# Will this change to a Trainium2 kernel pass its check?

The kernel runs 3 model parts in a row (tinystar, lstm, stablelm) on the 8 cores of one Trainium2 chip. It is written with Tile and Bass and kept as a source tree under src/, which a build step joins into one file. The check builds it, runs it in the instruction-level simulator with the race detector on, and compares the outputs with a reference. The source before the change passes.

## The change

~~~diff
--- a/src/common/consts.py
+++ b/src/common/consts.py
@@ -2,7 +2,7 @@
 from src.common.order import Section
 from src.common.types import BF16, F32, P, Act, Alu
 class Consts:
-    def __init__(self, lanes, arena, first):
+    def __init__(self, lanes, arena, first, rows):
         nc = lanes.nc
         region = arena.region("const")
         self.ident = region.take("ident", [P, P], BF16)
@@ -24,10 +24,12 @@
             n = s.dve.mark(nc.vector.memset(self.minus_half[:], -0.5))
             s.act.wait(s.dve, n)
             self.table(s, Act.Exp)
+            for t in rows:
+                s.dve.mark(nc.vector.memset(t[:], 0.0))
             s.dve.wait(s.pool, made)
             s.dve.mark(nc.vector.tensor_copy(self.ident[:], ident32[:]))
             s.done(s.pool, count, ident32)
-            s.done(s.dve, self.ident, self.ones, self.minus_half, ident32)
+            s.done(s.dve, self.ident, self.ones, self.minus_half, ident32, *rows)
     def load_core(self, s):
         return s.load(self.loaded, self.core[:], self.count[:, bass.ds(self.pid, 1)], self.core, self.count)
     def table(self, s, function):
--- a/src/duet.py
+++ b/src/duet.py
@@ -65,13 +65,13 @@
         return (
             (self.second_drive, self.pump(3), self.drive(1, low), self.turn(4)),
             (self.drive(1, high), self.own_inputs, self.columns, self.pump(3), self.drive(2, low), self.turn(2), self.decode.prepare),
-            (self.product(0), self.drive(2, (2,)), self.first_rows, self.pump(2), self.drive(2, (3,)), self.turned_rows(0), self.turn(4)),
+            (self.product(0), self.drive(2, (2,)), self.first_rows, self.drive(2, (3,)), self.turned_rows(0), self.turn(4)),
             (self.pump(3), self.drive(3, low + high), self.turn(2)),
-            (self.own_columns, self.pump(3), self.qkv(0), self.qkv(1), self.rotate),
+            (self.own_columns, self.pump(4), self.qkv(0), self.qkv(1), self.rotate),
             (self.pump(3), self.queries, self.product(1), self.scores(0), self.turned_rows(1), self.rows(0)),
-            (self.pump(3), self.product(2), self.scores(1), self.scores(2), self.rows(1), self.weigh(0), self.weigh(1), self.rows(2), self.spread(0), self.spread(1)),
+            (self.pump(4), self.product(2), self.scores(1), self.scores(2), self.rows(1), self.weigh(0), self.weigh(1), self.rows(2), self.spread(0), self.spread(1)),
             (self.pump(4), self.scores(3), self.rows(3), self.weigh(2), self.weigh(3), self.qkv(2), self.mixed(0), self.mixed(1), self.spread(2),
-             self.taken(0), self.spread(3), self.finished(0), self.mixed(2), self.mixed(3)),
+             self.taken(0), self.finished(0), self.spread(3), self.mixed(2), self.mixed(3)),
         )
     def sends(self):
         ls, sl, gather = self.ls, self.sl, self.exchange.gather
@@ -95,18 +95,18 @@
             else:
                 steps.run(lanes, arena, c, ls, n, self.exchange, pieces, sends)
         with Section(lanes, "mix") as s:
+            self.product(3)(s)
             self.taken(1)(s)
             self.finished(1)(s)
             self.turned_rows(2)(s)
         for half in range(2):
             self.exchange.gather(sl.mixall[half][:].rearrange("p r u b -> p r (u b)"), sl.mixt[half][:].rearrange("p u b -> p (u b)"))
-        output.run(lanes, arena, sl, 0)
         with Section(lanes, "rows") as s:
-            self.product(3)(s)
             self.turned_rows(3)(s)
             s.sp.wait(s.act, s.act.n)
         self.exchange.to_first(*(outputs.rows(ls, i) for i in range(2, 4)))
-        output.run(lanes, arena, sl, 1)
+        for half in range(2):
+            output.run(lanes, arena, sl, half)
         outputs.store_tokens()
         for i in range(1, 4):
             outputs.store_rows(i)
--- a/src/schedule.py
+++ b/src/schedule.py
@@ -41,13 +41,13 @@
     stream = Stream(lanes)
     def first(s, c):
         tinystar_load.first(s, ins, c, ts, lanes.dma())
-    c = Consts(lanes, arena, first)
+    c = Consts(lanes, arena, first, (*ts.rows, ls.b_in, sl.bias))
     outputs = Outputs(nc, outs, c.pid)
     stream.add(all_loads(ins, c, ts, ls, sl))
     keys, vectors = Keys(sl), [lanes.dma() for _ in range(2)]
     buffers = [*(t[:] for t in (*ts.kvall, *ts.htx, ts.partx, *ls.xt, *ls.state, sl.x, *sl.mixall, *sl.y2all)), *outputs.buffers()]
     with Exchange(tc, SENDS, buffers) as exchange:
         hand_over = lambda s, ready: lstm_start.turned(s, arena, c, ls, ready)
-        tinystar.run(lanes, arena, c, ts, stream, exchange, ins, vectors, (ls.b_in, sl.bias), ls.y0, hand_over, keys)
+        tinystar.run(lanes, arena, c, ts, stream, exchange, ins, vectors, ls.y0, hand_over, keys)
         Duet(lanes, arena, c, ls, sl, keys, stream, exchange, ins, vectors[0]).run(outputs)
 
--- a/src/tinystar/layers.py
+++ b/src/tinystar/layers.py
@@ -1,7 +1,7 @@
 from src.tinystar import attend, ffn, project, start
 from src.tinystar.config import E, LAYERS
-def run(lanes, arena, c, p, stream, exchange, ins, vectors, rows, y, tail, keys):
-    gap = start.run(lanes, arena, c, p, stream, ins, *vectors, (*p.rows, *rows))
+def run(lanes, arena, c, p, stream, exchange, ins, vectors, y, tail, keys):
+    gap = start.run(lanes, arena, c, p, stream, ins, *vectors)
     for l in range(LAYERS):
         project.run(lanes, arena, c, p, l)
         exchange.gather(p.kvall[l][:], p.kv[:])
--- a/src/tinystar/start.py
+++ b/src/tinystar/start.py
@@ -26,12 +26,10 @@
     s.done(s.dve, gap, p.mask, c.core)
     s.done(s.act, p.maskt, arena.pairs[3])
     s.done(s.pe, arena.pairs[3])
-def run(lanes, arena, c, p, stream, ins, vectors, others, rows):
+def run(lanes, arena, c, p, stream, ins, vectors, others):
     nc = lanes.nc
     gap = arena.region("act", skip=36 * 1024).take("gap", [P, 2 * P], F32)
     gaps(nc, gap)
-    for t in rows:
-        nc.gpsimd.memset(t[:], 0.0)
     with Section(lanes, "start") as s:
         load.first_vectors(s, ins, p, 0, vectors, nc.scalar)
         stream.pump(s, 2)
~~~

## Review

The diff moves the zeroing of ts.rows, ls.b_in and sl.bias into Consts and shifts pump counts in src/duet.py. Starting from the hunks in src/duet.py: what do pump, drive, own_columns, first_rows, product, taken and finished do?

~~~text
$ cat -n src/duet.py | sed -n '1,80p'
1	from src.common import norm
2	from src.common.order import Section
3	from src.common.types import Act
4	from src.common.warm import warm
5	from src.lstm import cell, project, start, steps
6	from src.stablelm import attend, heads, load, output
7	class Duet:
8	    def __init__(self, lanes, arena, c, ls, sl, keys, stream, exchange, ins, vectors):
9	        self.lanes, self.arena, self.c, self.ls, self.sl, self.stream, self.exchange = lanes, arena, c, ls, sl, stream, exchange
10	        self.keys, self.decode = keys, attend.Decode(lanes.nc, arena, c, sl)
11	        self.own, self.vectors, self.ins = lanes.dma(), vectors, ins
12	    def turn(self, n):
13	        return lambda s: self.keys.turn(s, n)
14	    def pump(self, n):
15	        return lambda s: self.stream.pump(s, n)
16	    def drive(self, i, quarters, step=(0, 1)):
17	        return lambda s: cell.drive(s, self.arena, self.c, self.ls, i, quarters, step)
18	    def second_drive(self, s):
19	        self.drive(0, range(4), (1,))(s)
20	    def columns(self, s):
21	        load.columns(s, self.arena, self.c, self.sl, 4)
22	    def warm(self, n):
23	        def piece(s):
24	            warm(s, self.arena, 5, self.c.ident[:], self.ls.w_back[:, 0, :], n)
25	            s.done(s.pe, self.c.ident)
26	        return piece
27	    def own_inputs(self, s):
28	        project.own_columns(s, self.c, self.ls, s.dve)
29	    def product(self, i):
30	        return lambda s: project.product(s, self.arena, self.c, self.ls, i, 7)
31	    def turned_rows(self, i):
32	        return lambda s: project.turned(s, self.arena, self.c, self.ls, i, 7)
33	    def first_rows(self, s):
34	        project.first_rows(s, self.arena, self.c, self.ls, 6)
35	    def statistics(self, s):
36	        heads.statistics(s, self.sl)
37	    def own_columns(self, s):
38	        load.own_input(s, self.c, self.sl, self.own)
39	    def qkv(self, part):
40	        return lambda s: heads.project(s, self.arena, self.c, self.sl, part)
41	    def rotate(self, s):
42	        heads.rotate(s, self.sl)
43	    def queries(self, s):
44	        heads.spread(s, self.arena, self.c, self.sl, self.decode)
45	    def scores(self, g):
46	        return lambda s: self.decode.scores(s, g)
47	    def rows(self, *groups):
48	        return lambda s: self.decode.rows(s, *groups)
49	    def weigh(self, g):
50	        return lambda s: self.decode.weigh(s, g)
51	    def spread(self, g):
52	        return lambda s: self.decode.spread(s, g)
53	    def mixed(self, g):
54	        return lambda s: self.decode.mix(s, g)
55	    def taken(self, half):
56	        def piece(s):
57	            self.decode.take(s, 2 * half)
58	            self.decode.take(s, 2 * half + 1)
59	            self.decode.new_weights(s, half)
60	        return piece
61	    def finished(self, half):
62	        return lambda s: self.decode.finish(s, half)
63	    def pieces(self):
64	        low, high = (0, 1), (2, 3)
65	        return (
66	            (self.second_drive, self.pump(3), self.drive(1, low), self.turn(4)),
67	            (self.drive(1, high), self.own_inputs, self.columns, self.pump(3), self.drive(2, low), self.turn(2), self.decode.prepare),
68	            (self.product(0), self.drive(2, (2,)), self.first_rows, self.pump(2), self.drive(2, (3,)), self.turned_rows(0), self.turn(4)),
69	            (self.pump(3), self.drive(3, low + high), self.turn(2)),
70	            (self.own_columns, self.pump(3), self.qkv(0), self.qkv(1), self.rotate),
71	            (self.pump(3), self.queries, self.product(1), self.scores(0), self.turned_rows(1), self.rows(0)),
72	            (self.pump(3), self.product(2), self.scores(1), self.scores(2), self.rows(1), self.weigh(0), self.weigh(1), self.rows(2), self.spread(0), self.spread(1)),
73	            (self.pump(4), self.scores(3), self.rows(3), self.weigh(2), self.weigh(3), self.qkv(2), self.mixed(0), self.mixed(1), self.spread(2),
74	             self.taken(0), self.spread(3), self.finished(0), self.mixed(2), self.mixed(3)),
75	        )
76	    def sends(self):
77	        ls, sl, gather = self.ls, self.sl, self.exchange.gather
78	        rows = lambda i: lambda: self.exchange.to_first(self.outputs.rows(ls, i))
79	        tokens, store = lambda: self.outputs.tokens(self.exchange, ls), self.outputs
80	        return ((), (), (lambda: gather(sl.x[:], ls.first[:]),), (), (rows(0),), (), (rows(1), lambda: store.store_rows(0)), (tokens,))
~~~

The lines showed what each piece calls; in particular product and turned_rows call project.product and project.turned with bank argument 7, and first_rows uses 6; run() lies past line 80. Following project from line 5 of src/duet.py: which tiles and pairs do product, first_rows, turned and own_columns write, read and release, now that product(3) precedes turned_rows(2)?

~~~text
$ cat -n src/lstm/project.py | sed -n '1,60p'
1	import concourse.bass as bass
2	from src.common import moves
3	from src.common.types import P, Act
4	from src.lstm.config import AHEAD, FT, KT, PER, SEQS
5	def own_columns(s, c, p, lane):
6	    for i, n in enumerate(AHEAD):
7	        src = p.xt[i][:].rearrange("p r (n f b) -> p n f r b", f=FT, b=PER)[:, :, bass.ds(c.pid % FT, 1)]
8	        out = p.xown[:, i:i + n, :].rearrange("p n (f r b) -> p n f r b", f=1, r=8)
9	        lane.mark((s.lanes.nc.scalar.copy if lane is s.act else s.lanes.nc.vector.tensor_copy)(out, src))
10	    s.done(lane, p.xown, *p.xt)
11	def product(s, arena, c, p, i, bank):
12	    nc = s.lanes.nc
13	    ps = arena.bank(bank)[:, 0:2 * SEQS]
14	    s.claim(s.pe, bank)
15	    for k in range(KT):
16	        nc.tensor.matmul(ps, lhsT=p.w_own[:, k, :], rhs=p.state[i][:, :, k, :], start=k == 0, stop=False)
17	    last = nc.tensor.matmul(ps, lhsT=c.ident[:], rhs=p.xown[:, 2 * i:2 * i + 2, :], start=False, stop=True)
18	    s.act.wait(s.pe, s.pe.mark(last))
19	    s.claim(s.act, "yt read")
20	    for t in range(2):
21	        out, src = p.yt[:, t, :].rearrange("p (b r) -> p r b", r=8), ps[:, t * SEQS:(t + 1) * SEQS].rearrange("p (r b) -> p r b", r=8)
22	        last = nc.scalar.activation(out, src, Act.Identity, bias=p.b_own[:, 0:1])
23	    n = s.act.mark(last)
24	    s.give(bank, s.act)
25	    s.give("yt", s.act, n)
26	    s.done(s.pe, p.w_own, p.state[i], p.xown, c.ident, arena.pairs[bank // 2])
27	    s.done(s.act, p.yt, p.b_own, arena.pairs[bank // 2])
28	def turned(s, arena, c, p, i, bank):
29	    ps = arena.bank16(bank)[0:SEQS, 0:2 * P]
30	    s.claim(s.pe, bank, "yt")
31	    n = moves.turn(s, c, ps, [p.yt[:, t, :] for t in range(2)])
32	    s.give("yt read", s.pe, n)
33	    s.give(bank, s.act, moves.copy_after(s, s.act, p.y1[i][:].rearrange("p t u -> p (t u)"), ps, (s.pe, n)))
34	    s.done(s.pe, p.yt, c.ident, arena.pairs[bank // 2])
35	    s.hand(s.act, p.y1[i])
36	    s.done(s.act, arena.pairs[bank // 2])
37	def first_rows(s, arena, c, p, bank):
38	    ps = arena.bank16(bank)[:, 0:P]
39	    s.claim(s.pe, bank, "yt")
40	    n = moves.turn(s, c, ps, [p.yt[:].rearrange("p t b -> p (t b)")[:, 0:P]])
41	    s.give(bank, s.dve, moves.copy_after(s, s.dve, p.first[:], ps, (s.pe, n)))
42	    s.done(s.pe, p.yt)
43	    s.hand(s.dve, p.first)
~~~

The lines showed that product writes p.yt on Act after claiming "yt read", and turned reads the same p.yt on PE after claiming "yt"; neither indexes yt by i. Hazard one: product(3) may overwrite product(2)'s yt before turned_rows(2) reads it. Following yt from lines 14 to 32: is it one buffer, and which other lines in src/ read or write it or its two claims?

~~~text
$ grep -rnE '\byt\b|yt read|b_in\b|\.bias\b|ts\.rows|p\.rows|self\.rows\b|turned_rows|self\.product\(|first_rows' src
src/duet.py:31:    def turned_rows(self, i):
src/duet.py:33:    def first_rows(self, s):
src/duet.py:34:        project.first_rows(s, self.arena, self.c, self.ls, 6)
src/duet.py:68:            (self.product(0), self.drive(2, (2,)), self.first_rows, self.pump(2), self.drive(2, (3,)), self.turned_rows(0), self.turn(4)),
src/duet.py:71:            (self.pump(3), self.queries, self.product(1), self.scores(0), self.turned_rows(1), self.rows(0)),
src/duet.py:72:            (self.pump(3), self.product(2), self.scores(1), self.scores(2), self.rows(1), self.weigh(0), self.weigh(1), self.rows(2), self.spread(0), self.spread(1)),
src/duet.py:73:            (self.pump(4), self.scores(3), self.rows(3), self.weigh(2), self.weigh(3), self.qkv(2), self.mixed(0), self.mixed(1), self.spread(2),
src/duet.py:78:        rows = lambda i: lambda: self.exchange.to_first(self.outputs.rows(ls, i))
src/duet.py:100:            self.turned_rows(2)(s)
src/duet.py:105:            self.product(3)(s)
src/duet.py:106:            self.turned_rows(3)(s)
src/duet.py:108:        self.exchange.to_first(*(outputs.rows(ls, i) for i in range(2, 4)))
src/tinystar/layers.py:4:    gap = start.run(lanes, arena, c, p, stream, ins, *vectors, (*p.rows, *rows))
src/tinystar/plan.py:40:        self.rows = [const.take(f"ts_rows{l}", [P, 2 * D], BF16) for l in range(LAYERS)]
src/tinystar/ffn.py:17:    out, bias = arena.bank(2 + h)[:, 0:part.stop - part.start], p.rows[l][:, row + part.start:row + part.stop]
src/tinystar/ffn.py:72:        s.done(s.pe, p.mix, p.rows[l], c.ones, pairs[1], c.ident)
src/tinystar/ffn.py:93:        s.done(s.pe, p.ht, p.htx[l], *downs, p.hid, p.rows[l], c.ones, *pairs)
src/tinystar/ffn.py:110:        s.done(s.pe, p.hid, p.partx, p.rows[l], pairs[1], c.ident, c.ones)
src/tinystar/load.py:28:        load(p.rows[l][0:1, h * D:(h + 1) * D], ins["tinystar_" + name][l:l + 1, :])
src/tinystar/load.py:29:    s.done(lane, p.rows[l], p.other16[l])
src/schedule.py:31:    w_back, w_in, h0a, h0b, c0, b_row, b_in, w_own = lstm_load.loads(ins, c, ls)
src/schedule.py:35:    return [*first, *second[:3], w_back, w_in, h0a, h0b, b_in, w_own, *second[3:], c0, b_row, *keys[:12], *w_q, *keys[12:], *w_k,
src/schedule.py:51:        tinystar.run(lanes, arena, c, ts, stream, exchange, ins, vectors, (ls.b_in, sl.bias), ls.y0, hand_over, keys)
src/lstm/project.py:19:    s.claim(s.act, "yt read")
src/lstm/project.py:21:        out, src = p.yt[:, t, :].rearrange("p (b r) -> p r b", r=8), ps[:, t * SEQS:(t + 1) * SEQS].rearrange("p (r b) -> p r b", r=8)
src/lstm/project.py:25:    s.give("yt", s.act, n)
src/lstm/project.py:27:    s.done(s.act, p.yt, p.b_own, arena.pairs[bank // 2])
src/lstm/project.py:30:    s.claim(s.pe, bank, "yt")
src/lstm/project.py:31:    n = moves.turn(s, c, ps, [p.yt[:, t, :] for t in range(2)])
src/lstm/project.py:32:    s.give("yt read", s.pe, n)
src/lstm/project.py:34:    s.done(s.pe, p.yt, c.ident, arena.pairs[bank // 2])
src/lstm/project.py:37:def first_rows(s, arena, c, p, bank):
src/lstm/project.py:39:    s.claim(s.pe, bank, "yt")
src/lstm/project.py:40:    n = moves.turn(s, c, ps, [p.yt[:].rearrange("p t b -> p (t b)")[:, 0:P]])
src/lstm/project.py:42:    s.done(s.pe, p.yt)
src/lstm/cell.py:20:            last = nc.tensor.matmul(out, lhsT=p.b_in[:, q * P:(q + 1) * P], rhs=c.ones[:, 0:SEQS], start=False, stop=False, skip_group_check=True)
src/lstm/cell.py:22:    s.done(s.pe, p.w_in, p.b_in, *(p.xt[min(2 * i + t, 1)] for t in steps), c.ones, arena.pairs[i % 2])
src/lstm/plan.py:21:        self.yt = act.take("ls_yt", [P, 2, SEQS], BF16)
src/lstm/plan.py:26:        self.b_in = const.take("ls_b_in", [P, 4 * P], BF16)
src/lstm/load.py:11:    bias = ins["lstm_b_in"].rearrange("(o g c u) -> o g c u", o=1, g=4, c=8)
(51 lines in all)
~~~

The open question from src/lstm/project.py lines 14, 19, 24, 25, 30 and 32 is what claim and give do. Following Section, imported in src/duet.py line 2 from src.common.order: does a claim wait for a matching pair, for the latest give, or does it refuse an unclaimed give?

~~~text
$ cat -n src/common/order.py | sed -n '1,80p'
1	class Lane:
2	    def __init__(self, engine, sem):
3	        self.engine, self.sem, self.n, self.seen = engine, sem, 0, {}
4	    def mark(self, inst, by=1):
5	        inst.then_inc(self.sem, by)
6	        self.n += by
7	        return self.n
8	    def wait(self, other, n):
9	        if n > self.seen.get(other, 0):
10	            self.engine.wait_ge(other.sem, n)
11	            self.seen[other] = n
12	    def wait_self(self):
13	        self.wait(self, self.n)
14	class Lanes:
15	    def __init__(self, tc, dmas):
16	        nc = tc.nc
17	        self.tc, self.nc = tc, nc
18	        self.spare = [tc.alloc_semaphore(f"dma{i}") for i in range(dmas)]
19	        self.pe = Lane(nc.tensor, tc.alloc_semaphore("lane_pe"))
20	        self.act = Lane(nc.scalar, tc.alloc_semaphore("lane_act"))
21	        self.dve = Lane(nc.vector, tc.alloc_semaphore("lane_dve"))
22	        self.pool = Lane(nc.gpsimd, tc.alloc_semaphore("lane_pool"))
23	        self.sp = Lane(nc.sync, None)
24	        self.dmas = []
25	    def dma(self):
26	        lane = Lane(None, self.spare.pop(0))
27	        self.dmas.append(lane)
28	        return lane
29	class Section:
30	    def __init__(self, lanes, name):
31	        self.lanes, self.name, self.keys, self.credits, self.arrivals = lanes, name, {}, {}, {}
32	        self.ends, self.hands, self.banks = {}, [], {}
33	        self.pe, self.act, self.dve, self.pool, self.sp = lanes.pe, lanes.act, lanes.dve, lanes.pool, lanes.sp
34	    def _all(self):
35	        return [self.pe, self.act, self.dve, self.pool, self.sp, *self.lanes.dmas]
36	    def __enter__(self):
37	        for lane in self._all():
38	            lane.n, lane.seen = 0, {}
39	        self.guard = self.lanes.tc.tile_critical(name=self.name, done=self.keys)
40	        self.guard.__enter__()
41	        return self
42	    def done(self, lane, *tensors):
43	        self.banks.update({(lane, t.name): (lane.n, t) for t in tensors if t.name.startswith("banks")})
44	        self.ends.setdefault(lane, {}).update((t.name, t) for t in tensors if not t.name.startswith("banks"))
45	    def hand(self, lane, *tensors, skip=0):
46	        self.hands.append((lane, lane.n + skip, tensors))
47	    def alone(self, c, lane, *tensors):
48	        self.hand(lane, *tensors)
49	        lane.mark(lane.engine.copy(c.spark[:], c.minus_half[:]) if lane is self.act else lane.engine.engine_nop())
50	    def early(self, lane, *tensors):
51	        lane.engine.clobber_nop([lane.engine.lower_ap(t[:]) for t in tensors])
52	    def give(self, what, lane, n=None):
53	        self.credits.setdefault(what, []).append((lane, lane.n if n is None else n))
54	    def claim(self, lane, *what):
55	        for one in what:
56	            for other, n in self.credits.pop(one, ()):
57	                lane.wait(other, n)
58	    def arrived(self, lane, tensor):
59	        for dma, n in self.arrivals.get(tensor.name, ()):
60	            lane.wait(dma, n)
61	    def load(self, lane, out, in_, *tensors, engine=None, run=None):
62	        cap = {"max_dma_last_dim": run} if run else {}
63	        n = lane.mark((engine or self.lanes.nc.sync).dma_start(out=out, in_=in_, **cap), 16)
64	        if tensors:
65	            self.done(lane, *tensors)
66	        return n
67	    def __exit__(self, *args):
68	        if args[0] is None:
69	            for (lane, _), (n, bank) in self.banks.items():
70	                self.keys.setdefault((lane.sem, n), []).append(bank[:])
71	            for lane, n, tensors in self.hands:
72	                self.keys.setdefault((lane.sem, min(n, lane.n)), []).extend(t[:] for t in tensors)
73	            for lane in self._all():
74	                if lane.n:
75	                    self.keys.setdefault((lane.sem, lane.n), []).extend(t[:] for t in self.ends.get(lane, {}).values())
76	        return self.guard.__exit__(*args)
~~~

Line 21 of src/lstm/plan.py shows one ls_yt buffer, and claim (src/common/order.py 55 to 57) adds no wait or refusal when nothing was given; as product(3) precedes turned_rows(2), product(3) may overwrite yt first. Hazard two: loads delayed by pump against keys.turn and qkv. From pump and turn in src/duet.py lines 13 and 15: where do they stand?

~~~text
$ grep -rnE 'pump\(|\.turn\(|def turn|class Keys|class Stream|\.queue|arrived\(|arrivals|Keys\(|keys\[|second\[|stream\.|self\.turned|self\.next|keys\.turn' src
src/duet.py:12:    def turn(self, n):
src/duet.py:13:        return lambda s: self.keys.turn(s, n)
src/duet.py:14:    def pump(self, n):
src/duet.py:15:        return lambda s: self.stream.pump(s, n)
src/duet.py:31:    def turned_rows(self, i):
src/duet.py:66:            (self.second_drive, self.pump(3), self.drive(1, low), self.turn(4)),
src/duet.py:67:            (self.drive(1, high), self.own_inputs, self.columns, self.pump(3), self.drive(2, low), self.turn(2), self.decode.prepare),
src/duet.py:68:            (self.product(0), self.drive(2, (2,)), self.first_rows, self.pump(2), self.drive(2, (3,)), self.turned_rows(0), self.turn(4)),
src/duet.py:69:            (self.pump(3), self.drive(3, low + high), self.turn(2)),
src/duet.py:70:            (self.own_columns, self.pump(3), self.qkv(0), self.qkv(1), self.rotate),
src/duet.py:71:            (self.pump(3), self.queries, self.product(1), self.scores(0), self.turned_rows(1), self.rows(0)),
src/duet.py:72:            (self.pump(3), self.product(2), self.scores(1), self.scores(2), self.rows(1), self.weigh(0), self.weigh(1), self.rows(2), self.spread(0), self.spread(1)),
src/duet.py:73:            (self.pump(4), self.scores(3), self.rows(3), self.weigh(2), self.weigh(3), self.qkv(2), self.mixed(0), self.mixed(1), self.spread(2),
src/duet.py:89:            self.keys.turn(s, 6)
src/duet.py:100:            self.turned_rows(2)(s)
src/duet.py:106:            self.turned_rows(3)(s)
src/tinystar/layers.py:17:            ffn.run(lanes, arena, c, p, l, stream, exchange, (2, 2, 0), y, tail, lambda s: keys.turn(s, 14))
src/tinystar/start.py:24:    n = moves.turn(s, c, ps, [p.mask[:, j * P:(j + 1) * P] for j in range(2)])
src/tinystar/start.py:37:        stream.pump(s, 2)
src/tinystar/start.py:58:        stream.pump(s, loads)
src/tinystar/project.py:12:        n = norm.turn(s, c, 6 + h, ps, [p.xn[:, k::KT] for k in ks], ready)
src/tinystar/ffn.py:12:        s.arrived(s.pe, weights[k // 6])
src/tinystar/ffn.py:71:        stream.pump(s, loads[0])
src/tinystar/ffn.py:96:        stream.pump(s, loads[1])
src/tinystar/ffn.py:109:        stream.pump(s, loads[2])
src/tinystar/attend.py:12:        self.scored, self.topped, self.based, self.turned, self.weighed, self.mixed = ({} for _ in range(6))
src/tinystar/attend.py:31:        n = moves.turn(s, self.c, ps, [p.vrow[high, j, :] for j in range(JT)], high)
src/tinystar/attend.py:44:            nc.tensor.matmul(out[:, 0:tiles * P], lhsT=lhs, rhs=keys[:, b:b + tiles], start=True, stop=not last)
src/tinystar/attend.py:66:    def turn(self, g, unit):
src/tinystar/attend.py:77:        self.turned[g, unit] = s.pe.mark(last)
src/tinystar/attend.py:81:        s.act.wait(s.pe, self.turned[g, unit])
src/tinystar/attend.py:133:        stream.pump(s, loads)
src/tinystar/attend.py:154:                a.turn(g, unit)
src/schedule.py:27:        load.over(sl.keys[i])
src/schedule.py:35:    return [*first, *second[:3], w_back, w_in, h0a, h0b, b_in, w_own, *second[3:], c0, b_row, *keys[:12], *w_q, *keys[12:], *w_k,
src/schedule.py:46:    stream.add(all_loads(ins, c, ts, ls, sl))
src/schedule.py:47:    keys, vectors = Keys(sl), [lanes.dma() for _ in range(2)]
src/common/norm.py:18:def turn(s, c, bank, ps, tiles, ready):
src/common/norm.py:21:    return moves.turn(s, c, ps, tiles)
src/common/moves.py:2:def turn(s, c, out, tiles, rows=slice(0, P)):
(74 lines in all)
~~~

The grep for yt also listed src/schedule.py lines 31 and 35, which put the loads of w_own, keys, w_q and w_k in one order. Following the schedule hunk of the diff: are ts, ls and sl built before Consts at line 44, and in which order does the stream hold the loads that the moved pump calls take?

~~~text
$ cat -n src/schedule.py | sed -n '1,54p'
1	from src.common.arena import Arena
2	from src.common.consts import Consts
3	from src.common.exchange import Exchange
4	from src.common.order import Lanes
5	from src.common.stream import RING, Stream, split
6	from src.duet import Duet
7	from src.outputs import Outputs
8	from src.lstm import load as lstm_load
9	from src.lstm import start as lstm_start
10	from src.lstm.config import STEPS
11	from src.lstm.plan import Plan as LstmPlan
12	from src.stablelm import load as stablelm_load
13	from src.stablelm.keys import Keys
14	from src.stablelm.plan import Plan as StablelmPlan
15	from src.tinystar import layers as tinystar
16	from src.tinystar import load as tinystar_load
17	from src.tinystar.plan import Plan as TinystarPlan
18	SENDS = 2 + 2 * 2 + 2 + STEPS + 1 + 1 + STEPS // 2 + 2 + 2
19	DMAS = RING + 5
20	def all_loads(ins, c, ts, ls, sl):
21	    first, second = tinystar_load.loads(ins, ts, 0), tinystar_load.loads(ins, ts, 1)
22	    keys = stablelm_load.cache(sl.raw, ins["stablelm_k_past"], lambda out, src: split(out, src, 4))
23	    values = stablelm_load.cache(sl.values, ins["stablelm_v_past"], lambda out, src: split(out, src, 4))
24	    w_q, w_k, w_v, w_o = stablelm_load.weights(ins, sl)
25	    slots = ts.slots.tensors
26	    for i, load in enumerate(values[12:]):
27	        load.over(sl.keys[i])
28	    for i, slot in ((0, 5), (2, 2), (4, 3), (6, 4)):
29	        for load in values[i:i + 2]:
30	            load.over(slots[slot])
31	    w_back, w_in, h0a, h0b, c0, b_row, b_in, w_own = lstm_load.loads(ins, c, ls)
32	    for slot, loads in ((0, w_q), (1, w_k), (6, (c0, *w_v))):
33	        for load in loads:
34	            load.over(slots[slot])
35	    return [*first, *second[:3], w_back, w_in, h0a, h0b, b_in, w_own, *second[3:], c0, b_row, *keys[:12], *w_q, *keys[12:], *w_k,
36	            *values[:8], *w_v, *values[8:], *w_o]
37	def run(tc, ins, outs):
38	    nc = tc.nc
39	    arena, lanes = Arena(nc), Lanes(tc, DMAS)
40	    ts, ls, sl = TinystarPlan(arena), LstmPlan(arena), StablelmPlan(arena)
41	    stream = Stream(lanes)
42	    def first(s, c):
43	        tinystar_load.first(s, ins, c, ts, lanes.dma())
44	    c = Consts(lanes, arena, first)
45	    outputs = Outputs(nc, outs, c.pid)
46	    stream.add(all_loads(ins, c, ts, ls, sl))
47	    keys, vectors = Keys(sl), [lanes.dma() for _ in range(2)]
48	    buffers = [*(t[:] for t in (*ts.kvall, *ts.htx, ts.partx, *ls.xt, *ls.state, sl.x, *sl.mixall, *sl.y2all)), *outputs.buffers()]
49	    with Exchange(tc, SENDS, buffers) as exchange:
50	        hand_over = lambda s, ready: lstm_start.turned(s, arena, c, ls, ready)
51	        tinystar.run(lanes, arena, c, ts, stream, exchange, ins, vectors, (ls.b_in, sl.bias), ls.y0, hand_over, keys)
52	        Duet(lanes, arena, c, ls, sl, keys, stream, exchange, ins, vectors[0]).run(outputs)
~~~

Lines 40 to 44 of src/schedule.py show the plans built before Consts; line 35 shows the load order, with w_q between keys[:12] and keys[12:], and w_k after keys[12:]. Duet.run is still unseen. Following the second hunk of src/duet.py: in which order do the last section of steps, "mix", "rows", to_first and output.run stand, and who runs the pieces?

~~~text
$ cat -n src/duet.py | sed -n '76,120p'
76	    def sends(self):
77	        ls, sl, gather = self.ls, self.sl, self.exchange.gather
78	        rows = lambda i: lambda: self.exchange.to_first(self.outputs.rows(ls, i))
79	        tokens, store = lambda: self.outputs.tokens(self.exchange, ls), self.outputs
80	        return ((), (), (lambda: gather(sl.x[:], ls.first[:]),), (), (rows(0),), (), (rows(1), lambda: store.store_rows(0)), (tokens,))
81	    def run(self, outputs):
82	        self.outputs = outputs
83	        lanes, arena, c, ls, sl = self.lanes, self.arena, self.c, self.ls, self.sl
84	        start.send_inputs(ls, self.exchange)
85	        with Section(lanes, "start_state") as s:
86	            start.start_state(s, arena, c, ls)
87	            c.table(s, Act.Exp)
88	            load.small(s, self.ins, sl, self.vectors)
89	            self.keys.turn(s, 6)
90	        for n, (pieces, sends) in enumerate(zip(self.pieces(), self.sends())):
91	            if n == 3:
92	                steps.run(lanes, arena, c, ls, n, self.exchange, pieces, sends, (self.statistics,), lambda: norm.power(lanes, c, sl))
93	                with Section(lanes, "centre") as s:
94	                    heads.turned(s, arena, c, sl)
95	            else:
96	                steps.run(lanes, arena, c, ls, n, self.exchange, pieces, sends)
97	        with Section(lanes, "mix") as s:
98	            self.taken(1)(s)
99	            self.finished(1)(s)
100	            self.turned_rows(2)(s)
101	        for half in range(2):
102	            self.exchange.gather(sl.mixall[half][:].rearrange("p r u b -> p r (u b)"), sl.mixt[half][:].rearrange("p u b -> p (u b)"))
103	        output.run(lanes, arena, sl, 0)
104	        with Section(lanes, "rows") as s:
105	            self.product(3)(s)
106	            self.turned_rows(3)(s)
107	            s.sp.wait(s.act, s.act.n)
108	        self.exchange.to_first(*(outputs.rows(ls, i) for i in range(2, 4)))
109	        output.run(lanes, arena, sl, 1)
110	        outputs.store_tokens()
111	        for i in range(1, 4):
112	            outputs.store_rows(i)
113	        self.exchange.to_first(*((sl.y2all[half][rows], sl.y2[half][rows], lambda r, half=half, rows=rows: sl.y2all[half][rows, r, :])
114	                                 for half, rows in enumerate((slice(0, 64), slice(64, 128)))))
115	        for half in range(2):
116	            outputs.store_last(sl.y2all[half], half)
~~~

How many loads one pump takes was not answered by the grep. Following Stream, imported in src/schedule.py line 5 from src.common.stream: how many loads does pump(n) issue, what does a load over a tile wait for, and what happens when pump runs past the end?

~~~text
$ cat -n src/common/stream.py | sed -n '1,60p'
1	RING = 10
2	RUN, LONG = 512, 1536
3	def split(out, in_, n):
4	    return [(out[:, i:i + n], in_[:, i:i + n]) for i in range(0, out.shape[1], n)]
5	class Load:
6	    def __init__(self, tensor, *copies, run=None):
7	        self.tensor, self.copies, self.names, self.run = tensor, copies, [tensor.name], run
8	    def over(self, *tensors):
9	        self.names += [t.name for t in tensors]
10	        return self
11	class Slots:
12	    def __init__(self, tensors):
13	        self.tensors, self.put, self.got = tensors, 0, 0
14	    def free(self, s, *tensors):
15	        s.hand(s.pe, *tensors)
16	        for t in tensors:
17	            s.give(t.name, s.pe)
18	    def load(self, view, run=RUN):
19	        self.put += 1
20	        t = self.tensors[(self.put - 1) % len(self.tensors)]
21	        return Load(t, *split(t[:], view, 1 if run == RUN else 2), run=run)
22	    def halves(self, low, high, run=RUN):
23	        load, n = self.load(low), 1 if run == RUN else 2
24	        half = load.tensor.shape[0] // 2
25	        return Load(load.tensor, *split(load.tensor[0:half], low, n), *split(load.tensor[half:], high, n), run=run)
26	    def take(self):
27	        self.got += 1
28	        return self.tensors[(self.got - 1) % len(self.tensors)]
29	class Stream:
30	    def __init__(self, lanes):
31	        self.lanes = lanes
32	        self.rings = [lanes.dma() for i in range(RING)]
33	        self.loads, self.sent = [], 0
34	    def add(self, loads):
35	        self.loads += loads
36	    def pump(self, s, n=1):
37	        for load in self.loads[self.sent:self.sent + n]:
38	            lane = self.rings[self.sent % RING]
39	            s.sp.wait(lane, lane.n)
40	            s.claim(s.sp, *load.names)
41	            for out, in_ in load.copies:
42	                s.load(lane, out, in_, run=load.run)
43	            s.hand(lane, load.tensor)
44	            s.arrivals.setdefault(load.tensor.name, []).append((lane, lane.n))
45	            self.sent += 1
~~~

Hazard three is the reorder of taken(0), finished(0) and spread(3) at line 74 of src/duet.py. Following attend.Decode from line 10 of that file: which banks and credits do take, new_weights, finish, spread and mix claim and give, and can finish(0) before spread(3) lose a wait or block?

~~~text
$ cat -n src/stablelm/attend.py | sed -n '60,139p'
60	        self.note(s, s.act, "weighed", g)
61	        s.done(s.dve, p.stat, pair)
62	        s.done(s.act, p.stat, p.weights, pair)
63	    def spread(self, s, g):
64	        nc, p = self.nc, self.p
65	        col = lambda i: p.stat[:, i, g:g + 1]
66	        self.follow(s, s.dve, "weighed", g)
67	        s.dve.mark(nc.vector.tensor_tensor(col(4), col(3), col(2), Alu.add))
68	        s.dve.wait_self()
69	        s.dve.mark(nc.vector.reciprocal(col(4), col(4)))
70	        s.dve.wait_self()
71	        s.dve.mark(nc.vector.tensor_scalar(p.weights[:, g, :], p.weights[:, g, :], col(4), None, Alu.mult))
72	        s.dve.mark(nc.vector.tensor_tensor(col(5), col(2), col(4), Alu.mult))
73	        s.dve.wait_self()
74	        s.dve.mark(nc.vector.transpose(p.back[:, g, :], p.weights[:, g, :]))
75	        s.dve.wait_self()
76	        src = p.back[:, g, :].rearrange("p (r s b) -> p r s b", r=2, s=2)
77	        out = p.px[g][:].rearrange("p r (h s) b -> p h r s b", s=2)
78	        s.act.wait(s.dve, s.dve.n)
79	        for h in range(HEADS):
80	            rows = slice(h * PER, (h + 1) * PER)
81	            moves.copy(s, s.dve if h < 2 else s.act, out[rows, h], src[rows])
82	        for lane in (s.act, s.dve):
83	            self.note(s, lane, "spread", g)
84	            s.done(lane, p.stat, p.weights, p.back, p.px[g])
85	    def mix(self, s, g):
86	        nc, p, bank = self.nc, self.p, MIX[g]
87	        s.claim(s.pe, bank)
88	        self.follow(s, s.pe, "spread", g)
89	        ps = self.arena.bank(bank)[:, 0:8 * PER]
90	        for b in range(g * PER, (g + 1) * PER):
91	            values, at = p.values[b // CHUNK], b % PER * 8
92	            s.arrived(s.pe, values)
93	            for pair in range(2):
94	                last = nc.tensor.matmul(ps[:, at:at + 8], lhsT=values[:, b % CHUNK, pair * P:(pair + 1) * P], rhs=p.px[g][:, pair, :, b % PER],
95	                                        start=at == 0 and pair == 0, stop=b % PER == PER - 1 and pair == 1, skip_group_check=True)
96	        s.pe.mark(last)
97	        self.note(s, s.pe, "mixed", g)
98	        s.done(s.pe, p.px[g], self.arena.pairs[bank // 2], *p.values[PARTS * g:PARTS * (g + 1)])
99	    def take(self, s, g):
100	        p, pair = self.p, self.arena.pairs[MIX[g] // 2]
101	        src = self.arena.bank(MIX[g])[:, 0:8 * PER].rearrange("p (b h s) -> p s h b", h=HEADS, s=2)
102	        for t, lane in enumerate((s.act, s.dve)):
103	            rows = slice(t * E, (t + 1) * E)
104	            self.follow(s, lane, "mixed", g)
105	            moves.copy(s, lane, p.m1[rows, :, g * PER:(g + 1) * PER], src[rows, t])
106	            self.note(s, lane, "taken", g)
107	            s.give(MIX[g], lane)
108	            s.done(lane, p.m1, pair)
109	    def new_weights(self, s, half):
110	        rows = slice(half * 64, half * 64 + 64)
111	        for g in (2 * half, 2 * half + 1):
112	            self.follow(s, s.dve, "spread", g)
113	        s.dve.wait_self()
114	        s.claim(s.pe, 6)
115	        s.give(6, s.dve, regroup(s, self.p, self.arena.bank(6), self.p.stat[:, 5, :], self.p.stat[:, 6, :], half, rows))
116	    def finish(self, s, half):
117	        nc, p = self.nc, self.p
118	        rows = slice(half * 64, half * 64 + 64)
119	        for g in (2 * half, 2 * half + 1):
120	            self.follow(s, s.pe, "taken", g)
121	        s.claim(s.pe, 2 + half)
122	        ps = self.arena.bank(2 + half)[rows, 0:OWN]
123	        for h in range(HEADS):
124	            last = nc.tensor.matmul(ps[:, h * E:(h + 1) * E], lhsT=p.m1[:, h, rows], rhs=p.stack[:], start=h == 0, stop=h == 3, skip_group_check=True)
125	        n = s.pe.mark(last)
126	        heads = lambda t: t.rearrange("p (h e) -> p h e", e=E)
127	        new = heads(p.qkv[rows, 2 * OWN:])
128	        s.claim(s.dve, "qkv")
129	        s.dve.wait_self()
130	        s.dve.mark(nc.vector.tensor_tensor(heads(p.mix32[rows, :]), new, p.stat[rows, 6, :].unsqueeze(2).to_broadcast([64, HEADS, E]), Alu.mult))
131	        s.dve.wait_self()
132	        s.dve.wait(s.pe, n)
133	        n = s.dve.mark(nc.vector.tensor_tensor(p.mixb[rows, :], p.mix32[rows, :], ps, Alu.add))
134	        s.claim(s.pe, 7)
135	        s.pe.wait(s.dve, n)
136	        out = self.arena.bank16(7)[:, 0:P]
137	        n = moves.turn(s, self.c, out, [p.mixb[rows, u * P:(u + 1) * P] for u in range(2)], rows)
138	        s.give(7, s.dve, moves.copy_after(s, s.dve, p.mixt[half][:].rearrange("p u b -> p (u b)"), out, (s.pe, n)))
139	        s.done(s.pe, p.m1, p.stack, p.mixb, self.c.ident, self.arena.pairs[1], self.arena.pairs[3])
~~~

Hazard four is the zeroing moved into Consts, where row tiles get DVE memsets. Following the hunk of src/common/consts.py: does the DVE count there meet other waits, and where do s.done and the loads of first stand around it?

~~~text
$ cat -n src/common/consts.py | sed -n '1,45p'
1	import concourse.bass as bass
2	from src.common.order import Section
3	from src.common.types import BF16, F32, P, Act, Alu
4	class Consts:
5	    def __init__(self, lanes, arena, first):
6	        nc = lanes.nc
7	        region = arena.region("const")
8	        self.ident = region.take("ident", [P, P], BF16)
9	        self.ones = region.take("ones", [P, 2 * P], BF16)
10	        self.core = region.take("core_col", [P, 1], F32)
11	        self.minus_half = region.take("minus_half", [P, 1], F32)
12	        ident32 = self.ident32 = region.take("ident32", [P, P], F32)
13	        self.count = count = region.take("count8", [P, 8], F32)
14	        self.pid = nc.partition_id()
15	        self.spark = region.take("spark", [P, 1], F32)
16	        self.loaded = lanes.dma()
17	        with Section(lanes, "consts") as s:
18	            first(s, self)
19	            s.pool.mark(nc.gpsimd.iota(count[:], [[1, 8]], base=0, channel_multiplier=0, allow_small_or_imprecise_dtypes=True))
20	            n = s.pool.mark(nc.gpsimd.memset(ident32[:], 0.0))
21	            s.pool.wait(s.pool, n)
22	            made = s.pool.mark(nc.gpsimd.affine_select(ident32[:], ident32[:], [[-1, P]], Alu.not_equal, 1.0, base=0, channel_multiplier=1))
23	            s.dve.mark(nc.vector.memset(self.ones[:], 1.0))
24	            n = s.dve.mark(nc.vector.memset(self.minus_half[:], -0.5))
25	            s.act.wait(s.dve, n)
26	            self.table(s, Act.Exp)
27	            s.dve.wait(s.pool, made)
28	            s.dve.mark(nc.vector.tensor_copy(self.ident[:], ident32[:]))
29	            s.done(s.pool, count, ident32)
30	            s.done(s.dve, self.ident, self.ones, self.minus_half, ident32)
31	    def load_core(self, s):
32	        return s.load(self.loaded, self.core[:], self.count[:, bass.ds(self.pid, 1)], self.core, self.count)
33	    def table(self, s, function):
34	        s.act.mark(s.lanes.nc.scalar.activation(self.spark[:], self.minus_half[:], function))
35	        s.done(s.act, self.spark, self.minus_half)
~~~

Answers: in src/duet.py lines 100 to 106 turned_rows(2) precedes product(3); pump takes the next n loads of its list, after a wait for the ring lane and a claim on each load's names (src/common/stream.py 37 to 40); finish(0) claims nothing that spread(3) gives; Consts counts stay in DVE order. Open hazard: product(3) fills bank 7 ahead of take(2) and take(3), which read MIX[g]. Following MIX from line 86 of src/stablelm/attend.py: which banks is it, and what do follow and note do?

~~~text
$ cat -n src/stablelm/attend.py | sed -n '1,59p'
1	from src.common import moves
2	from src.common.types import P, Act, Alu, Axis
3	from src.stablelm.config import CHUNK, E, HEADS, OWN, PARTS, PER, SCALE
4	from src.stablelm.heads import regroup
5	SCORES = MIX = (4, 5, 0, 1)
6	class Decode:
7	    def __init__(self, nc, arena, c, p):
8	        self.nc, self.arena, self.c, self.p = nc, arena, c, p
9	        self.counts = {}
10	    def note(self, s, lane, *key):
11	        self.counts.setdefault((s, *key), []).append((lane, lane.n))
12	    def follow(self, s, lane, *key):
13	        for other, n in self.counts.get((s, *key), ()):
14	            lane.wait(other, n)
15	    def prepare(self, s):
16	        for t in (self.p.qx, *self.p.px):
17	            s.dve.mark(self.nc.vector.memset(t[:], 0.0))
18	        s.done(s.dve, self.p.qx, *self.p.px)
19	    def scores(self, s, g):
20	        nc, p, bank = self.nc, self.p, SCORES[g]
21	        s.claim(s.pe, bank)
22	        ps = self.arena.bank(bank)[:, 0:P].rearrange("p (h b) -> p h b", b=PER)
23	        for keys in p.keys[PARTS * g:PARTS * (g + 1)]:
24	            s.claim(s.pe, ("turned", keys.name))
25	        self.follow(s, s.pe, "queries")
26	        for b in range(g * PER, (g + 1) * PER):
27	            keys = p.keys[b // CHUNK]
28	            for t in range(2):
29	                last = nc.tensor.matmul(ps[:, :, b % PER], lhsT=keys[:, b % CHUNK, :, t], rhs=p.qx[:, t, :, b], start=b % PER + t == 0,
30	                                        stop=b % PER + t == PER, skip_group_check=True)
31	        s.pe.mark(last)
32	        self.note(s, s.pe, "scored", g)
33	        for keys in p.keys[PARTS * g:PARTS * (g + 1)]:
34	            s.give(keys.name, s.pe)
35	        s.done(s.pe, p.qx, self.arena.pairs[bank // 2], *p.keys[PARTS * g:PARTS * (g + 1)])
36	    def turned_scores(self, g):
37	        return self.arena.bank(SCORES[g])[:, P:2 * P]
38	    def rows(self, s, *groups):
39	        p, counts = self.p, []
40	        for g in groups:
41	            self.follow(s, s.act, "scored", g)
42	            counts.append(moves.copy(s, s.act, p.scores[:, g, :], self.arena.bank(SCORES[g])[:, 0:P]))
43	            s.done(s.act, p.scores, self.arena.pairs[SCORES[g] // 2])
44	        for g, n in zip(groups, counts):
45	            s.pe.wait(s.act, n)
46	            s.pe.mark(self.nc.tensor.transpose(self.turned_scores(g), p.scores[:, g, :], self.c.ident32[:]))
47	            self.note(s, s.pe, "rows", g)
48	            s.done(s.pe, p.scores, self.arena.pairs[SCORES[g] // 2], self.c.ident32)
49	    def weigh(self, s, g):
50	        nc, p, pair = self.nc, self.p, self.arena.pairs[SCORES[g] // 2]
51	        col = lambda i: p.stat[:, i, g:g + 1]
52	        self.follow(s, s.dve, "rows", g)
53	        s.dve.mark(nc.vector.reduce_max(col(1), self.turned_scores(g), axis=Axis.X))
54	        s.dve.wait_self()
55	        n = s.dve.mark(nc.vector.tensor_scalar(col(1), col(1), col(0), -SCALE, Alu.max, Alu.mult))
56	        s.act.wait(s.dve, n)
57	        s.act.mark(nc.scalar.activation(p.weights[:, g, :], self.turned_scores(g), Act.Exp, bias=col(1), scale=SCALE, accum_out=col(3)))
58	        s.act.mark(nc.scalar.activation(col(2), col(0), Act.Exp, bias=col(1), scale=SCALE))
59	        s.give(SCORES[g], s.act)
~~~

MIX is (4, 5, 0, 1) at line 5, so product(3) in bank 7 spares the four mixed banks; that hazard closes. Open is the order of output.run against to_first in src/duet.py lines 103 to 109. Following output from line 6 of that file: does output.run touch banks, credits or tiles of the "rows" section, and can its two halves run back to back?

~~~text
$ cat -n src/stablelm/output.py | sed -n '1,50p'
1	from src.common.order import Section
2	from src.common.types import Alu
3	from src.stablelm.config import KT, OWN
4	def run(lanes, arena, p, half):
5	    nc = lanes.nc
6	    rows = slice(half * 64, half * 64 + 64)
7	    with Section(lanes, f"output{half}") as s:
8	        ps = arena.bank(2 + half)[rows, 0:OWN]
9	        s.early(s.pe, arena.pairs[1])
10	        for k in range(KT):
11	            last = nc.tensor.matmul(ps, lhsT=p.mixall[half][:, k // 2, k % 2, :], rhs=p.w_o[:, k, :], start=k == 0, stop=k == KT - 1)
12	        n = s.pe.mark(last)
13	        s.dve.wait(s.pe, n)
14	        s.dve.mark(nc.vector.tensor_tensor(p.y2[half][rows, :], p.xown[rows, :], ps, Alu.add))
15	        s.done(s.pe, p.w_o, p.mixall[half], arena.pairs[1])
16	        s.done(s.dve, p.y2[half], p.xown, arena.pairs[1])
~~~

Answer: output.run uses bank 2 + half and its own tiles, clobbers pairs[1] and touches no yt, bank 7 or p.y1 (src/stablelm/output.py 7 to 16), so two halves back to back share nothing new with "rows". Hazard one fires: product(3) replaces yt before turned_rows(2). What does the check report for the changed kernel?

## Verdict

1. The change zeroes the row tiles in Consts on DVE, moves pump counts, swaps finished(0) with spread(3), puts product(3) first in "mix", and runs both output halves after the to_first of rows 2 and 3.
2. Before: product(2) in the seventh piece filled ls_yt; turned_rows(2) in "mix" read it; product(3) came later, in "rows" (src/duet.py 72, 100, 105).
3. Now product(3) precedes turned_rows(2). ls_yt is one buffer without an index (src/lstm/plan.py 21). The claim "yt read" finds no credit in the new section and adds no wait (src/common/order.py 31, 55-57; src/lstm/project.py 19-25).
4. turned_rows(2) claims "yt", given by product(3), so the read is ordered: no race and no cycle there. It copies product(3)'s rows into y1[2]; turned_rows(3) repeats them in y1[3]. to_first sends rows 2 and 3, so output row 2 is likely wrong.
5. Bank 7: take reads MIX (4, 5, 0, 1); finish claims 7 after product(3) gives it. Closed.
6. finish(0) claims no credit of spread(3) (src/stablelm/attend.py 63-84, 116-139). Closed.
7. Pump totals stay 24, never ahead of before. Delayed loads against keys.turn: which loads come late was not counted; weighed as open, small.
8. Consts memsets stay in DVE order, released by s.done; the later row loads were not read in full, so that is open but small.

Forecast: wrong values.

## The check

~~~text
tile_stack_tinystar_lstm_stablelm.py: 35 modules, 1679 lines
Relative error of output 0 in the simulator: 4.565e-03
Relative error of output 1 in the simulator: 5.658e-01
Relative error of output 2 in the simulator: 5.973e-03
E   AssertionError: relative error 5.658289e-01 > 2e-2 in output 1
E   assert 0.565828928141875 < 0.02
1 failed
~~~

## Finding the cause

The check failed with relative error 5.658289e-01 in output 1 while outputs 0 and 2 stayed near 5e-03, which fits rows lost in ls_yt, but the lines so far do not name output 1. Following Outputs, called in src/schedule.py line 45: which tensor does rows(ls, i) send, and which output does store_rows write?

~~~text
$ grep -rnE 'class Outputs|def |y1|outs\[|\brows' src/outputs.py
4:class Outputs:
5:    def __init__(self, nc, outs, pid):
8:        self.y1 = [nc.dram_tensor(f"y1all{i}", [SEQS, 8, 2 * P], BF16) for i in range(STEPS // 2)]
9:    def buffers(self):
10:        return [self.y0[:, :, :], *(t[:, :, :] for t in self.y1)]
11:    def tokens(self, exchange, ls):
13:    def rows(self, ls, i):
14:        return self.y1[i][:, :, :], ls.y1[i][:].rearrange("b t u -> b (t u)"), lambda r: self.y1[i][:, r, :]
15:    def store_tokens(self):
16:        self.nc.sync.dma_start(out=self.outs[0].rearrange("(i c) d -> i c d", c=8), in_=self.y0[:, :, :], max_dma_last_dim=512,
18:    def store_rows(self, i):
21:            rows = self.outs[1][first:first + SEQS, :].rearrange("b (r u) -> b r u", u=P)
22:            self.nc.sync.dma_start(out=rows, in_=self.y1[i][:, :, k * P:(k + 1) * P], cond=self.pid < 1)
23:    def store_last(self, y2, half):
24:        rows = slice(half * 64, half * 64 + 64)
25:        self.nc.sync.dma_start(out=self.outs[2][rows, :], in_=y2[rows].rearrange("b r n -> b (r n)"), cond=self.pid < 1)
~~~

Following the "mix" hunk of src/duet.py from the diff: what do the lines of the "mix" and "rows" sections read exactly in the changed source, so that turned_rows(2) can be set ahead of product(3)?

~~~text
$ cat -n src/duet.py | sed -n '90,118p'
90	        for n, (pieces, sends) in enumerate(zip(self.pieces(), self.sends())):
91	            if n == 3:
92	                steps.run(lanes, arena, c, ls, n, self.exchange, pieces, sends, (self.statistics,), lambda: norm.power(lanes, c, sl))
93	                with Section(lanes, "centre") as s:
94	                    heads.turned(s, arena, c, sl)
95	            else:
96	                steps.run(lanes, arena, c, ls, n, self.exchange, pieces, sends)
97	        with Section(lanes, "mix") as s:
98	            self.product(3)(s)
99	            self.taken(1)(s)
100	            self.finished(1)(s)
101	            self.turned_rows(2)(s)
102	        for half in range(2):
103	            self.exchange.gather(sl.mixall[half][:].rearrange("p r u b -> p r (u b)"), sl.mixt[half][:].rearrange("p u b -> p (u b)"))
104	        with Section(lanes, "rows") as s:
105	            self.turned_rows(3)(s)
106	            s.sp.wait(s.act, s.act.n)
107	        self.exchange.to_first(*(outputs.rows(ls, i) for i in range(2, 4)))
108	        for half in range(2):
109	            output.run(lanes, arena, sl, half)
110	        outputs.store_tokens()
111	        for i in range(1, 4):
112	            outputs.store_rows(i)
113	        self.exchange.to_first(*((sl.y2all[half][rows], sl.y2[half][rows], lambda r, half=half, rows=rows: sl.y2all[half][rows, r, :])
114	                                 for half, rows in enumerate((slice(0, 64), slice(64, 128)))))
115	        for half in range(2):
116	            outputs.store_last(sl.y2all[half], half)
~~~

Following turn and copy_after, called in src/lstm/project.py lines 31 and 33: which waits and marks do they place, so that a PE turn of yt at the head of "mix" and the Act copy after it stay ordered with product(3)?

~~~text
$ cat -n src/common/moves.py | sed -n '1,30p'
1	from src.common.types import P
2	def turn(s, c, out, tiles, rows=slice(0, P)):
3	    n, at = rows.stop - rows.start, 0
4	    for t in tiles:
5	        cols = t.shape[-1]
6	        last = s.lanes.nc.tensor.transpose(out[0:cols, at:at + n], t, c.ident[rows, rows])
7	        at += n
8	    return s.pe.mark(last)
9	def copy(s, lane, out, in_):
10	    nc = s.lanes.nc
11	    return lane.mark((nc.scalar.copy if lane is s.act else nc.vector.tensor_copy)(out, in_))
12	def copy_after(s, lane, out, in_, *counts):
13	    for other, n in counts:
14	        lane.wait(other, n)
15	    return copy(s, lane, out, in_)
~~~

Answers: rows(ls, i) sends ls.y1[i] and store_rows writes outs[1] (src/outputs.py 14 and 21); src/duet.py 98 to 101 put product(3) ahead of turned_rows(2); moves.turn marks once on PE and copy_after waits before its copy. What does the check report once turned_rows(2) stands before product(3) in "mix"?

The assertion names output 1, relative error 5.658289e-01. store_rows fills outs[1] from y1 (src/outputs.py 21 and 22), and rows(ls, i) sends ls.y1[i] there (line 14). ls_yt is one buffer (src/lstm/plan.py 21). product(2), in the seventh piece (src/duet.py 72), fills it; turned_rows(2) is to empty it into y1[2]. The change put product(3) at line 98, ahead of turned_rows(2) at line 101, so product(3) overwrites ls_yt first. Credits are new in each Section, so "yt read" has none there and claim waits for nothing (src/common/order.py 31, 55 to 57). turned_rows(2) then waits for product(3)'s "yt" and copies its rows into y1[2]; turned_rows(3) copies them again into y1[3]. The read of ls_yt in turned_rows(2) is ordered after product(3)'s write, and the check names no race.

~~~diff
--- a/src/duet.py
+++ b/src/duet.py
@@ -95,10 +95,10 @@
             else:
                 steps.run(lanes, arena, c, ls, n, self.exchange, pieces, sends)
         with Section(lanes, "mix") as s:
+            self.turned_rows(2)(s)
             self.product(3)(s)
             self.taken(1)(s)
             self.finished(1)(s)
-            self.turned_rows(2)(s)
         for half in range(2):
             self.exchange.gather(sl.mixall[half][:].rearrange("p r u b -> p r (u b)"), sl.mixt[half][:].rearrange("p u b -> p (u b)"))
         with Section(lanes, "rows") as s:
~~~

The check likely passes: turned_rows(2) reads product(2)'s yt, product(3) then claims "yt read" and bank 7, finish(1) claims bank 7 from product(3), and turned_rows(3) reads yt in "rows". Output 1 likely falls to an error near the others.

~~~text
tile_stack_tinystar_lstm_stablelm.py: 35 modules, 1679 lines
Relative error of output 0 in the simulator: 4.565e-03
Relative error of output 1 in the simulator: 4.891e-03
Relative error of output 2 in the simulator: 5.973e-03
1 passed
~~~

The fix was run again with one part left out at a time (lines of the changed kernel):
- src/duet.py:98: needed; without it: E   concourse.bass_interp.WorkerFailure: Worker process crashed during simulation: 1 (exit code 1), 3 (exit code 1), 6 (exit code 1), 7 (exit code 1), 8 (exit code 1)
- src/duet.py:101: needed; without it: E   AssertionError: relative error 5.658289e-01 > 2e-2 in output 1

## Why

ls_yt is a single buffer (src/lstm/plan.py 21): each product fills it and each turned_rows(i) copies it into y1[i]. The change put product(3) ahead of turned_rows(2) in "mix", so product(2)'s rows were overwritten before they were read. turned_rows(2) claimed "yt" as given by product(3), so it read in good order, but the wrong rows, into y1[2]; output 1 had relative error 5.658289e-01. With turned_rows(2) moved first the error was 4.891e-03 and the check passed; with a second turned_rows(2) left after product(3), 5.658289e-01 returned. In these runs output 1 was wrong where a turned_rows(2) ran after product(3) had refilled ls_yt, and held where the only turned_rows(2) came before product(3), as in the source before the change.

Read before the verdict: src/duet.py:1-80, src/lstm/project.py:1-60, src/common/order.py:1-80, src/schedule.py:1-54, src/duet.py:76-120, src/common/stream.py:1-60, src/stablelm/attend.py:60-139, src/common/consts.py:1-45, src/stablelm/attend.py:1-59, src/stablelm/output.py:1-50.
